# Will this change to a Trainium2 kernel pass its check?

The kernel runs 3 model parts in a row (internlm, longf, tinymoe) on the 8 cores of one Trainium2 chip. It is written with Tile and Bass and kept as a source tree under src/, which a build step joins into one file. The check builds it, runs it in the instruction-level simulator with the race detector on, and compares the outputs with a reference. The source before the change passes.

## The change

~~~diff
--- a/src/common/norms.py
+++ b/src/common/norms.py
@@ -10,17 +10,18 @@
     for n in range(parts):
         nc.vector.bn_stats(scratch[:, 6 * n : 6 * n + 6], z[:, n * size : (n + 1) * size])
     nc.vector.bn_aggr(out, scratch[:, : 6 * parts])
-def spread(nc, out, z, mean, root, shift):
-    nc.vector.scalar_tensor_tensor(shift, mean, -1.0, root, ALU.mult, ALU.mult)
-    nc.scalar.activation(out, z, FN.Identity, bias=shift, scale=root)
 def layer_norm(nc, out, z, gain, bias, eps, scratch, wide, half):
-    rows = z.shape[0]
+    rows, size = z.shape[0], z.shape[-1] // 2
     stats, mine, root, shift = (scratch[:rows, a:b] for a, b in ((0, 12), (12, 14), (14, 15), (15, 16)))
     row_stats(nc, mine, z, stats)
     inverse_root(nc, root, mine[:, 1:2], eps, half[:rows, :])
-    spread(nc, wide, z, mine[:, 0:1], root, shift)
-    nc.vector.tensor_tensor(wide, wide, gain, ALU.mult)
-    nc.vector.tensor_tensor(out, wide, bias, ALU.add)
+    nc.vector.scalar_tensor_tensor(shift, mine[:, 0:1], -1.0, root, ALU.mult, ALU.mult)
+    parts = [slice(n * size, (n + 1) * size) for n in range(2)]
+    for part in parts:
+        nc.scalar.activation(wide[:, part], z[:, part], FN.Identity, bias=shift, scale=root)
+    for part in parts:
+        nc.vector.tensor_tensor(wide[:, part], wide[:, part], gain[:, part], ALU.mult)
+        nc.vector.tensor_tensor(out[:, part], wide[:, part], bias[:, part], ALU.add)
 def layer_norm_pairs(nc, out, z, gain, bias, eps, scratch, wide, half):
     stats, mine, other, total = scratch[:, 0:6], scratch[:, 6:8], scratch[:, 8:10], scratch[:, 10:12]
     gap, square, var, root, mean, shift = (scratch[:, n : n + 1] for n in range(12, 18))
@@ -33,13 +34,14 @@
     nc.vector.scalar_tensor_tensor(var, total[:, 1:2], 0.5, square, ALU.mult, ALU.add)
     inverse_root(nc, root, var, eps, half)
     nc.vector.tensor_single_scalar(mean, total[:, 0:1], 0.5, ALU.mult)
-    spread(nc, wide, z, mean, root, shift)
+    nc.vector.scalar_tensor_tensor(shift, mean, -1.0, root, ALU.mult, ALU.mult)
+    nc.scalar.activation(wide, z, FN.Identity, bias=shift, scale=root)
     for h in range(2):
         rows, columns = slice(64 * h, 64 * h + 64), slice(z.shape[-1] * h, z.shape[-1] * (h + 1))
         nc.vector.tensor_tensor(wide[rows], wide[rows], gain[rows, columns], ALU.mult)
         nc.vector.tensor_tensor(out[rows], wide[rows], bias[rows, columns], ALU.add)
-def add_parts(nc, out, parts):
-    nc.vector.tensor_tensor(parts[:, 0:4, :], parts[:, 0:4, :], parts[:, 4:8, :], ALU.add)
-    nc.vector.tensor_tensor(parts[:, 0:2, :], parts[:, 0:2, :], parts[:, 2:4, :], ALU.add)
-    nc.vector.tensor_tensor(out, parts[:, 0, :], parts[:, 1, :], ALU.add)
+def add_parts(engine, out, parts):
+    engine.tensor_tensor(parts[:, 0:4, :], parts[:, 0:4, :], parts[:, 4:8, :], ALU.add)
+    engine.tensor_tensor(parts[:, 0:2, :], parts[:, 0:2, :], parts[:, 2:4, :], ALU.add)
+    engine.tensor_tensor(out, parts[:, 0, :], parts[:, 1, :], ALU.add)
 
--- a/src/longf/near.py
+++ b/src/longf/near.py
@@ -56,7 +56,7 @@
         copy(k.nc, engine, part[:], plan.near_down[:, columns])
         link.gather(parts[:], part[:], "R t c -> S t R c")
 def finish(k, plan):
-    for columns, parts in zip(COLUMNS, plan.near_parts):
-        add_parts(k.nc, plan.near_sum[:, columns], parts[:])
+    for columns, parts, engine in zip(COLUMNS, plan.near_parts, (k.nc.vector, k.nc.gpsimd)):
+        add_parts(engine, plan.near_sum[:, columns], parts[:])
     norm(k, plan, plan.near_y[:], plan.near_sum[:], "m")
 
--- a/src/longf/own.py
+++ b/src/longf/own.py
@@ -37,7 +37,7 @@
 def scatter_parts(link, plan):
     link.scatter(plan.parts[:], plan.part[:].rearrange("p r s t -> p r (s t)"), "R p S c -> S p R c")
 def finish(k, link, plan):
-    add_parts(k.nc, plan.total[:].rearrange("p s t -> p (s t)"), plan.parts[:])
+    add_parts(k.nc.vector, plan.total[:].rearrange("p s t -> p (s t)"), plan.parts[:])
     bank = k.lone.take("flip", [P, BLOCKS, P], BF16)
     for s in range(STEPS):
         h, b = divmod(s, BLOCKS)
--- a/src/longf/plan.py
+++ b/src/longf/plan.py
@@ -17,24 +17,25 @@
         self._near(k)
         self._own(k)
     def _attention(self, k):
-        s = k.area(WORK, WORK_END)
-        self.xT = s.ring("x2T", [P, STEPS, P], BF16, 2, "attn2")
+        s = k.area(EARLY, LATE)
+        self.weights = s.ring("weights2", [P, 3, P], BF16, 4, "attn2-crit2")
+        self.weightsT = s.ring("weights2T", [P, 3, P], BF16, 4, "attn2-crit2")
         self.qkv = s.take("qkv2", [P, TILES, QKV], BF16, "attn2-crit2")
         self.qkT = s.take("qk2T", [P, 2, TOKENS], BF16, "attn2-crit2")
+        s = k.area(WORK, WORK_END - 1760)
+        self.mix = s.take("mix2", [P, TOKENS], BF16, "attn2-ffn2")
+        self.mix_all = s.take("mix2_all", [P, CORES, OWN], BF16, "attn2-ffn2")
+        self.near_wide = s.take("near_wide", [NEAR, WIDTH], BF16, "crit2")
+        self.weighted, self.flipped = {}, {}
+    def _near(self, k):
+        s = k.area(LATE, LATE + 12_288)
+        self.xT = s.ring("x2T", [P, STEPS, P], BF16, 2, "attn2")
         self.small = s.ring("small2", [P, 4, HEADS], F32, 4, "attn2-crit2")
-        self.mix = s.take("mix2", [P, TOKENS], BF16, "attn2-ffn2")
         self.near_mix = s.take("near_mix", [P, NEAR], BF16, "attn2-crit2")
         self.near_mix_all = s.take("near_mix_all", [P, CORES, NEAR], BF16, "attn2-crit2")
-        self.mix_all = s.take("mix2_all", [P, CORES, OWN], BF16, "attn2-ffn2")
         self.near_mask = s.take("near_mask", [NEAR, NEAR_TILES * P], BF16, "attn2-crit2")
         self.picks = [s.take("pick", [P, NEAR], BF16, "attn2-crit2") for _ in range(2)]
         self.near_hidden = s.take("near_hidden", [P, HIDDEN_STEPS, NEAR], BF16, "crit2")
-        self.weighted, self.flipped = {}, {}
-    def _near(self, k):
-        s = k.area(EARLY, LATE)
-        self.weights = s.ring("weights2", [P, 3, P], BF16, 4, "attn2-crit2")
-        self.weightsT = s.ring("weights2T", [P, 3, P], BF16, 4, "attn2-crit2")
-        self.near_wide = s.take("near_wide", [NEAR, WIDTH], BF16, "crit2")
         self.near_mid = s.take("near_mid", [NEAR, WIDTH], BF16, "crit2")
         self.near_midT = s.take("near_midT", [P, STEPS, NEAR], BF16, "crit2")
         self.near_part = [s.take("near_part", [NEAR, width], BF16, "crit2") for width in NEAR_PARTS]
--- a/src/schedule.py
+++ b/src/schedule.py
@@ -44,7 +44,7 @@
         self.k.stream.load(loads, self.mark)
     def begin(self):
         self.load(loads1.first_loads(self.k, self.one))
-        self.connect([t[:] for t in self.one.mix_all + self.one.y_all], 2 * TILES1)
+        self.connect([t[:] for t in self.one.mix_all[:-1] + self.one.y_all[:-1]], 2 * (TILES1 - 1))
     def internlm(self):
         k, p = self.k, self.one
         return {
@@ -66,7 +66,8 @@
             tokens2.keep_rows(k, p, self.one, j)
             tokens2.flip_tokens(k, p, self.one, j)
         def near_links():
-            self.connect([t[:] for t in (p.near_mix_all, *p.near_parts)], 3, "near")
+            last = (self.one.mix_all[-1], self.one.y_all[-1])
+            self.connect([t[:] for t in (p.near_mix_all, *p.near_parts, *last)], 5, "near")
         def last_links():
             arrivals = (p.mix_all, p.midT_all, p.parts, self.three.parts, self.three.y_all)
             self.connect([t[:] for t in arrivals] + [p.y_rows[:, :]], 6, "last")
--- a/src/score.py
+++ b/src/score.py
@@ -4,19 +4,19 @@
 J20 T0 J21 K1 V0 J22 F3 S1 J23 R4 C
 J30 T1 J31 K2 V1 J32 F4 S2 J33
 J40 T2 J41 K3 V2 J42 S3 J43 y3 O1 T3
-K4 V3 g0 g1 g2 g3 S4 O2 O3 T4 V4 N
+K4 V3 O2 O0 S4 O3
 """
 CROSSING = """
-O0 X0 P0 H0 X1 P1 H1 O4 Q0 w0 y3
+X0 P0 H0 X1 P1 H1 Q0 N y2
 """
 LONGF = """
-X2 x1 U1@1 U2@1 U3@1 P2 H2 a0 n0 M B a1 a2 t0 v0 X3 P3 H3 y2
-n1 x2 E1@2 U4@2 U0@2 y4
-n2 n3 n4 w1 n5 t1 v1 w2 t2 v2 y2
-n6 Q1 w3 t3 v3 W o0
+X2 x1 U1@1 U2@1 U3@1 P2 H2 a0 n0 T4 a1 a2 V4 g0 g1
+n1 x2 E1@2 g2 g3 y2
+n2 n3 n4 n5 O4 B M w0 t0 v0 w1 X3 P3 H3 t1 v1
+n6 Q1 w2 x3 U4@3 U0@3 Y0@3 E2@3 w3 t2 v2 y4 t3 v3 W o0
 """
 TINYMOE = """
-m0 x3 Y0@3 E2@3 m1 L0 m2 A0 Y1 Y2 L1 D0 A1 E3 Y3 o1 L2 D1 A2 E4 Y4 o2 D2 L3 A3 D3
-u0 u1 u2 d0 d1 d2 d3 d4 d5 o3 L4 A4 D4 Z0 o4 Z1 Z2
+m0 m1 L0 m2 A0 Y1 Y2 L1 o1 D0 A1 E3 Y3 L2 o2 D1 A2 E4 Y4 D2
+u0 u1 u2 d0 d1 d2 d3 d4 d5 o3 L3 A3 D3 L4 A4 D4 Z0 o4 Z1 Z2
 """
 
--- a/src/tinymoe/plan.py
+++ b/src/tinymoe/plan.py
@@ -6,7 +6,7 @@
 PLACES = (
     (A, "attn1-moe", A + 2 * MATRIX, "attn1-moe"),
     (B, "load-moe", B + 2 * MATRIX, "load-moe"),
-    (C + MATRIX, "attn2-moe", C, "moe"),
+    (C + MATRIX, "ffn2-moe", C, "moe"),
     (A, "moe2", A + 2 * MATRIX, "moe2"),
     (B, "moe2", B + 2 * MATRIX, "moe2"),
 )
~~~

## Review

The diff moves longf tiles between areas named EARLY, LATE, WORK and WORK_END and changes a phase in PLACES. This look opens src/longf/plan.py, the file with most of the moved tiles. Which offsets and phases do its areas use, and which tiles lie beside the moved ones?

~~~text
$ cat -n src/longf/plan.py | sed -n '1,80p'
1	from src.common.arena import D, Ring
2	from src.common.memory import BIASES, EARLY, GATHERED, LATE, WEIGHTS2, WORK, WORK_END, X_OWN, Y_ALL
3	from src.common.types import BF16, CORES, F32, P
4	from src.longf.config import HALF, HEADS, HIDDEN_STEPS, NEAR, NEAR_PARTS, NEAR_TILES, NORMS, OWN, QKV, ROWS, STEPS, TILES, TOKENS, WIDTH
5	class Plan:
6	    def __init__(self, k):
7	        a = k.arena
8	        s = k.area(WEIGHTS2, X_OWN)
9	        self.w_qkv = s.take("w2_qkv", [P, STEPS, QKV], BF16, "load-attn2")
10	        self.w_o = s.take("w2_o", [P, STEPS, WIDTH], BF16, "load-ffn2")
11	        self.w_up = s.take("w2_up", [P, STEPS, HIDDEN_STEPS * P], BF16, "load-ffn2")
12	        self.w_down = s.take("w2_down", [P, HIDDEN_STEPS, WIDTH], BF16, "load-ffn2")
13	        s = k.area(BIASES, WORK)
14	        self.rows = s.take("rows", [ROWS, WIDTH], BF16, "load-ffn2")
15	        self.b_up = s.take("b_up", [HIDDEN_STEPS, P], BF16, "load-ffn2")
16	        self._attention(k)
17	        self._near(k)
18	        self._own(k)
19	    def _attention(self, k):
20	        s = k.area(WORK, WORK_END)
21	        self.xT = s.ring("x2T", [P, STEPS, P], BF16, 2, "attn2")
22	        self.qkv = s.take("qkv2", [P, TILES, QKV], BF16, "attn2-crit2")
23	        self.qkT = s.take("qk2T", [P, 2, TOKENS], BF16, "attn2-crit2")
24	        self.small = s.ring("small2", [P, 4, HEADS], F32, 4, "attn2-crit2")
25	        self.mix = s.take("mix2", [P, TOKENS], BF16, "attn2-ffn2")
26	        self.near_mix = s.take("near_mix", [P, NEAR], BF16, "attn2-crit2")
27	        self.near_mix_all = s.take("near_mix_all", [P, CORES, NEAR], BF16, "attn2-crit2")
28	        self.mix_all = s.take("mix2_all", [P, CORES, OWN], BF16, "attn2-ffn2")
29	        self.near_mask = s.take("near_mask", [NEAR, NEAR_TILES * P], BF16, "attn2-crit2")
30	        self.picks = [s.take("pick", [P, NEAR], BF16, "attn2-crit2") for _ in range(2)]
31	        self.near_hidden = s.take("near_hidden", [P, HIDDEN_STEPS, NEAR], BF16, "crit2")
32	        self.weighted, self.flipped = {}, {}
33	    def _near(self, k):
34	        s = k.area(EARLY, LATE)
35	        self.weights = s.ring("weights2", [P, 3, P], BF16, 4, "attn2-crit2")
36	        self.weightsT = s.ring("weights2T", [P, 3, P], BF16, 4, "attn2-crit2")
37	        self.near_wide = s.take("near_wide", [NEAR, WIDTH], BF16, "crit2")
38	        self.near_mid = s.take("near_mid", [NEAR, WIDTH], BF16, "crit2")
39	        self.near_midT = s.take("near_midT", [P, STEPS, NEAR], BF16, "crit2")
40	        self.near_part = [s.take("near_part", [NEAR, width], BF16, "crit2") for width in NEAR_PARTS]
41	        s = k.area(D + 1536, GATHERED)
42	        self.norms = s.take("norms", [P, len(NORMS), WIDTH], BF16, "attn2-ffn2")
43	        s = k.area(GATHERED, GATHERED + 12_288)
44	        self.near_parts = [s.take("near_parts", [NEAR, CORES, width], BF16, "attn2-crit2") for width in NEAR_PARTS]
45	        s = k.area(Y_ALL, Y_ALL + 4096)
46	        self.near_sum = s.take("near_sum", [NEAR, WIDTH], F32, "crit2")
47	        s = k.area(WORK_END - 1760, WORK_END)
48	        self.near_y = s.take("near_y", [NEAR, WIDTH], BF16, "crit2-out")
49	        self.scratch = s.ring("scratch2", [P, 24], F32, 2, "crit2-ffn2")
50	    def _own(self, k):
51	        s = k.area(Y_ALL + 12_288, BIASES)
52	        self.part = s.take("part2", [P, CORES, STEPS, OWN], BF16, "ffn2")
53	        self.mid = s.take("mid2", [P, HALF], BF16, "ffn2")
54	        self.midT = s.take("mid2T", [P, STEPS, OWN], BF16, "ffn2")
55	        s = k.area(X_OWN, Y_ALL)
56	        self.sum = s.take("sum2", [P, HALF], F32, "ffn2")
57	        self.total = s.take("total2", [P, STEPS, OWN], BF16, "ffn2")
58	        s = k.area(WEIGHTS2, WEIGHTS2 + 4608)
59	        self.hidden = s.take("hidden2", [P, HIDDEN_STEPS, TOKENS], BF16, "ffn2-out")
60	        self.wide = s.take("wide2", [P, HALF], BF16, "ffn2-out")
61	        self.y = s.take("y2", [P, HALF], BF16, "ffn2-out")
62	        s = k.area(GATHERED + 12_288, GATHERED + 20_480)
63	        self.midT_all = s.take("mid2T_all", [P, CORES, STEPS, OWN], BF16, "attn2-ffn2")
64	        self.x_own = s.take("x2_own", [P, HALF], BF16, "attn2-ffn2")
65	        self.biases = s.take("biases", [P, HIDDEN_STEPS + STEPS], BF16, "attn2-ffn2")
66	        self.eighth = s.take("b_down_eighth", [P, STEPS], F32, "attn2-ffn2")
67	        s = k.area(D + 28_672, D + 36_864)
68	        self.parts = s.take("parts2", [P, CORES, STEPS * OWN], BF16, "attn2-ffn2")
69	        self.x_rows = k.nc.dram_tensor("x2_rows", [TOKENS, WIDTH], BF16)
70	        self.y_rows = k.nc.dram_tensor("y2_rows", [TOKENS, WIDTH], BF16)
~~~

The areas in src/longf/plan.py use constants imported from src/common/memory.py at line 2. Their values were not in those lines, though the neighbouring tiles were. The moved tiles share areas by phase. What byte offsets do EARLY, LATE, WORK and WORK_END have in memory.py?

~~~text
$ cat -n src/common/memory.py | sed -n '1,60p'
1	from src.common.arena import C, D, END
2	from src.common.program import CONSTANTS_END
3	WEIGHTS2 = CONSTANTS_END
4	X_OWN = WEIGHTS2 + 23_040
5	Y_ALL = X_OWN + 2560
6	BIASES = Y_ALL + 5 * 4096
7	WORK = BIASES + 1792
8	WORK_END = END
9	EARLY = C
10	LATE = C + 12_288
11	GATHERED = D + 8192
~~~

EARLY is C, LATE is C + 12_288, WORK is BIASES + 1792 and WORK_END is END, so C, D and END come from src/common/arena.py by line 1. The absolute values are still missing. How does arena.py place tiles, and what do phase strings such as attn2-crit2 mean?

~~~text
$ cat -n src/common/arena.py | sed -n '1,80p'
1	from math import prod
2	from src.common.types import BYTES
3	SLOT = 36_864
4	A, B, C, D = (n * SLOT for n in range(4))
5	SMALL = 4 * SLOT
6	END = 212_800
7	BANK = 2048
8	PHASES = ("load", "attn1", "proj1", "attn2", "crit2", "ffn2", "moe", "moe2", "out")
9	def size_of(shape, dtype):
10	    return -(-prod(shape[1:]) * BYTES[dtype] // 32) * 32
11	class Arena:
12	    def __init__(self, tc, stack):
13	        self.pool = stack.enter_context(tc.sbuf_pool(name="arena", bufs=1))
14	        self.banks = stack.enter_context(tc.psum_pool(name="banks", bufs=1))
15	        self.spots = []
16	        self.count = 0
17	    def fresh(self, name):
18	        self.count += 1
19	        return f"{name}_{self.count}"
20	    def claim(self, name, at, size, life):
21	        first, last = (PHASES.index(x) for x in (life.split("-") * 2)[:2])
22	        assert at % 32 == 0 and at + size <= END, (name, at, size)
23	        for other, lo, hi, since, until in self.spots:
24	            clash = at < hi and lo < at + size and first <= until and since <= last
25	            assert not clash, f"{name} and {other} share bytes"
26	        self.spots.append((name, at, at + size, first, last))
27	    def put(self, name, shape, dtype, at):
28	        label = self.fresh(name)
29	        return self.pool.tile(list(shape), dtype, name=label, tag=label, offset=at)
30	    def sbuf(self, name, shape, dtype, at, life):
31	        self.claim(name, at, size_of(shape, dtype), life)
32	        return self.put(name, shape, dtype, at)
33	    def psum(self, name, shape, dtype, bank):
34	        assert bank + -(-prod(shape[1:]) * BYTES[dtype] // BANK) <= 8, name
35	        label = self.fresh(name)
36	        return self.banks.tile(list(shape), dtype, name=label, tag=label, offset=bank * BANK)
37	class Area:
38	    def __init__(self, arena, start, end):
39	        self.arena, self.at, self.end = arena, start, end
40	    def _room(self, name, shape, dtype, count=1):
41	        at = self.at
42	        self.at += size_of(shape, dtype) * count
43	        assert self.at <= self.end, f"{name} ends at {self.at}, past {self.end}"
44	        return at
45	    def take(self, name, shape, dtype, life):
46	        return self.arena.sbuf(name, shape, dtype, self._room(name, shape, dtype), life)
47	    def ring(self, name, shape, dtype, count, life):
48	        return Ring(self.arena, name, shape, dtype, self._room(name, shape, dtype, count), count, life)
49	class Banks:
50	    def __init__(self, arena, banks, width=1):
51	        self.arena, self.places, self.turn = arena, banks[::width], 0
52	    def take(self, name, shape, dtype):
53	        bank = self.places[self.turn % len(self.places)]
54	        self.turn += 1
55	        return self.arena.psum(name, shape, dtype, bank)
56	class Ring:
57	    def __init__(self, arena, name, shape, dtype, at, count, life):
58	        self.arena, self.name, self.shape, self.dtype, self.at, self.count, self.turn = arena, name, list(shape), dtype, at, count, 0
59	        self.size = size_of(shape, dtype)
60	        arena.claim(name, at, self.size * count, life)
61	    def take(self):
62	        at = self.at + self.size * (self.turn % self.count)
63	        self.turn += 1
64	        return self.arena.put(self.name, self.shape, self.dtype, at)
~~~

The diff changes PLACES in src/tinymoe/plan.py at C + MATRIX from attn2-moe to ffn2-moe, while in memory.py EARLY is C and LATE lies 12_288 above it. Which tiles use the PLACES slots, and which other tiles of that plan lie from C on?

~~~text
$ cat -n src/tinymoe/plan.py | sed -n '1,70p'
1	from src.common.arena import A, B, C, D
2	from src.common.memory import GATHERED, WORK, WORK_END, Y_ALL
3	from src.common.types import BF16, CORES, F32, P
4	from src.tinymoe.config import COLUMNS, EXPERTS, HIDDEN, HIDDEN_STEPS, SOURCE_WIDTH, STEPS, TOKENS, WIDTH
5	MATRIX = 12_288
6	PLACES = (
7	    (A, "attn1-moe", A + 2 * MATRIX, "attn1-moe"),
8	    (B, "load-moe", B + 2 * MATRIX, "load-moe"),
9	    (C + MATRIX, "attn2-moe", C, "moe"),
10	    (A, "moe2", A + 2 * MATRIX, "moe2"),
11	    (B, "moe2", B + 2 * MATRIX, "moe2"),
12	)
13	class Plan:
14	    def __init__(self, k):
15	        a = k.arena
16	        self.gate, self.up, self.down = [], [], []
17	        for lift, lift_life, lower, lower_life in PLACES:
18	            self.gate.append(a.sbuf("gate", [P, STEPS, HIDDEN], BF16, lift, lift_life))
19	            self.up.append(a.sbuf("up", [P, STEPS, HIDDEN], BF16, lift + MATRIX, lift_life))
20	            self.down.append(a.sbuf("down", [P, HIDDEN_STEPS, WIDTH], BF16, lower, lower_life))
21	        s = k.area(Y_ALL, Y_ALL + 12_288)
22	        self.hT = s.take("hT", [P, STEPS, TOKENS], BF16, "moe-moe2")
23	        self.root = s.take("root3", [P, TOKENS], F32, "moe-moe2")
24	        self.factor = s.take("factor", [P, EXPERTS, TOKENS], F32, "moe-moe2")
25	        self.gated = s.ring("gated", [P, HIDDEN_STEPS, TOKENS], F32, 2, "moe-moe2")
26	        self.lifted = s.ring("lifted", [P, HIDDEN_STEPS, TOKENS], F32, 2, "moe-moe2")
27	        self.hidden = s.ring("hidden3", [P, HIDDEN_STEPS, TOKENS], BF16, 2, "moe-moe2")
28	        s = k.area(WORK + 13_824, WORK_END - 1760)
29	        self.mean_square = s.take("mean_square3", [TOKENS, 1], F32, "moe")
30	        self.scale = s.take("scale3", [TOKENS, 1], F32, "moe")
31	        self.high = s.take("high", [TOKENS, 1], BF16, "moe")
32	        self.low = s.take("low", [TOKENS, 1], F32, "moe")
33	        self.scales = s.take("scales", [TOKENS, 2, TOKENS], BF16, "moe")
34	        self.junk = a.sbuf("junk3", [TOKENS, SOURCE_WIDTH], BF16, D, "moe")
35	        s = k.area(Y_ALL - 256, Y_ALL)
36	        self.gain = s.take("gain3", [P, STEPS // 2, 2], BF16, "attn2-moe2")
37	        self.gates = s.take("gates", [TOKENS, EXPERTS], BF16, "attn2-moe2")
38	        s = k.area(GATHERED, GATHERED + 12_288)
39	        self.parts = s.take("parts3", [TOKENS, CORES, COLUMNS], F32, "ffn2-out")
40	        self.y_all = s.take("y3_all", [TOKENS, CORES, COLUMNS], BF16, "ffn2-out")
41	        self.total = s.take("total3", [TOKENS, COLUMNS], BF16, "ffn2-out")
42	        self.part = a.sbuf("part3", [TOKENS, WIDTH], F32, C, "moe2-out")
~~~

Arena.claim (src/common/arena.py:20-26) checks overlaps by declared phase and does not order instructions; src/tinymoe/plan.py:9 puts gate of the third expert at C + MATRIX, which is LATE, and line 19 puts its up MATRIX higher. The diff moves tokens of src/score.py, such as E2@3. How does src/schedule.py map each token to work?

~~~text
$ cat -n src/schedule.py | sed -n '1,80p'
1	import re
2	from contextlib import ExitStack
3	from src import score
4	from src.common.exchange import exchange
5	from src.common.pe import keep_warm
6	from src.common.program import Program
7	from src.common.types import F32, P
8	from src.internlm import attention as attention1
9	from src.internlm import loads as loads1
10	from src.internlm import output as output1
11	from src.internlm import qkv as qkv1
12	from src.internlm import tokens as tokens1
13	from src.internlm.config import STEPS as STEPS1
14	from src.internlm.config import TILES as TILES1
15	from src.internlm.plan import Plan as Plan1
16	from src.longf import attention as attention2
17	from src.longf import loads as loads2
18	from src.longf import near, own
19	from src.longf import qkv as qkv2
20	from src.longf import tokens as tokens2
21	from src.longf.plan import Plan as Plan2
22	from src.tinymoe import experts as experts3
23	from src.tinymoe import loads as loads3
24	from src.tinymoe import output as output3
25	from src.tinymoe import tokens as tokens3
26	from src.tinymoe.plan import Plan as Plan3
27	QUARTER = STEPS1 // 4
28	class Schedule:
29	    def __init__(self, k):
30	        self.k, self.core, self.pool_core = k, k.nc.sync.partition_id(), k.nc.gpsimd.partition_id()
31	        self.one, self.two, self.three = Plan1(k), Plan2(k), Plan3(k)
32	        self.links = ExitStack()
33	        self.link = self.mark = None
34	        self.steps = self.internlm() | self.longf() | self.tinymoe()
35	    def connect(self, outs, sends, stream=None):
36	        self.links.close()
37	        self.link = self.links.enter_context(exchange(self.k.tc, outs, sends, stream))
38	    def play(self, words):
39	        for word in words.split():
40	            name, numbers, mark = re.fullmatch(r"([A-Za-z])(\d*)(?:@(\d+))?", word).groups()
41	            self.mark = mark and int(mark)
42	            self.steps[name](*map(int, numbers))
43	    def load(self, loads):
44	        self.k.stream.load(loads, self.mark)
45	    def begin(self):
46	        self.load(loads1.first_loads(self.k, self.one))
47	        self.connect([t[:] for t in self.one.mix_all + self.one.y_all], 2 * TILES1)
48	    def internlm(self):
49	        k, p = self.k, self.one
50	        return {
51	            "I": lambda: self.load(loads1.output_loads(k, p)),
52	            "R": lambda i: tokens1.statistics(k, p, i, self.pool_core),
53	            "F": lambda i: tokens1.flip_tokens(k, p, i),
54	            "G": lambda c: tokens1.fold_gain(k, p, c),
55	            "J": lambda i, q: qkv1.project(k, p, i, range(q * QUARTER, (q + 1) * QUARTER)),
56	            "K": lambda i: qkv1.flip_heads(k, p, i),
57	            "S": lambda i: attention1.weigh(k, p, i),
58	            "T": lambda i: attention1.flip_weights(k, p, i),
59	            "V": lambda i: attention1.mix_values(k, self.link, p, i),
60	            "O": lambda i: output1.project_out(k, self.link, p, i),
61	            "U": lambda i: output1.store_output(k, p, i),
62	        }
63	    def longf(self):
64	        k, p = self.k, self.two
65	        def flip_tokens(j):
66	            tokens2.keep_rows(k, p, self.one, j)
67	            tokens2.flip_tokens(k, p, self.one, j)
68	        def near_links():
69	            self.connect([t[:] for t in (p.near_mix_all, *p.near_parts)], 3, "near")
70	        def last_links():
71	            arrivals = (p.mix_all, p.midT_all, p.parts, self.three.parts, self.three.y_all)
72	            self.connect([t[:] for t in arrivals] + [p.y_rows[:, :]], 6, "last")
73	        group = attention2.near_group()
74	        tile = attention2.tile_group
75	        near_steps = (
76	            lambda: near.begin_projection(k, p, self.one),
77	            lambda: near.end_projection(k, p),
78	            lambda: near.flip_mid(k, p),
79	            lambda: near.lift(k, p),
80	            lambda: near.begin_lower(k, p),
~~~

The PLACES entry changed by the diff is known from src/tinymoe/plan.py:9, but the order of loads is not. The old src/score.py and the semaphore setup named by connect in the diff are still unseen. Where are scores, marks, connect and stream loads defined in src?

~~~text
$ grep -rnE '^[A-Z][0-9A-Za-z ]*( |@)[A-Za-z0-9@ ]*$|def (connect|load|mark|area|split|gather|scatter|wait|keep|copy|norm|take)|semaphore|class ' src
src/tinymoe/output.py:12:def scatter(link, plan):
src/tinymoe/output.py:14:def gather(k, link, plan):
src/tinymoe/plan.py:13:class Plan:
src/score.py:2:R0 F0 G0 R1 I G1 b r E0 J00 J01 F1 J02 J03 R2
src/score.py:4:J20 T0 J21 K1 V0 J22 F3 S1 J23 R4 C
src/score.py:5:J30 T1 J31 K2 V1 J32 F4 S2 J33
src/score.py:6:J40 T2 J41 K3 V2 J42 S3 J43 y3 O1 T3
src/score.py:7:K4 V3 g0 g1 g2 g3 S4 O2 O3 T4 V4 N
src/score.py:10:O0 X0 P0 H0 X1 P1 H1 O4 Q0 w0 y3
src/score.py:13:X2 x1 U1@1 U2@1 U3@1 P2 H2 a0 n0 M B a1 a2 t0 v0 X3 P3 H3 y2
src/schedule.py:28:class Schedule:
src/schedule.py:35:    def connect(self, outs, sends, stream=None):
src/schedule.py:43:    def load(self, loads):
src/internlm/plan.py:6:class Plan:
src/common/arena.py:11:class Arena:
src/common/arena.py:37:class Area:
src/common/arena.py:45:    def take(self, name, shape, dtype, life):
src/common/arena.py:49:class Banks:
src/common/arena.py:52:    def take(self, name, shape, dtype):
src/common/arena.py:56:class Ring:
src/common/arena.py:61:    def take(self):
src/common/stream.py:5:class Load:
src/common/stream.py:10:class Stream:
src/common/stream.py:13:        self.hard = cycle([tc.alloc_semaphore(f"stream_{n}") for n in range(ring)])
src/common/stream.py:14:        self.soft = cycle([tc.alloc_semaphore(f"soft_{n}") for n in range(soft)])
src/common/stream.py:15:    def load(self, loads, mark=None):
src/common/order.py:2:class Marks:
src/common/order.py:5:    def mark(self, n):
src/common/evac.py:2:def copy(nc, engine, out, src):
src/common/consts.py:3:def keep(nc, tile, columns, compare, base, step, fill):
src/common/consts.py:7:class Consts:
src/common/exchange.py:3:class Exchange:
src/common/exchange.py:11:    def gather(self, out, src, pattern, **sizes):
src/common/exchange.py:13:    def scatter(self, out, src, pattern, **sizes):
src/common/pe.py:12:def keep_warm(nc, out, rows, count):
src/common/program.py:6:class Program:
src/common/program.py:25:    def area(self, start=CONSTANTS_END, end=END):
src/longf/tokens.py:7:def keep_rows(k, plan, before, j):
src/longf/near.py:30:def norm(k, plan, out, z, which):
src/longf/plan.py:5:class Plan:
(49 lines in all)
~~~

src/schedule.py:49-79 maps the first letters, connect closes the old links first, and marks go to k.stream.load. The grep gave src/common/stream.py, order.py and exchange.py as their definitions; the remaining letters are unread. What do N, M, B, E, Y, a, g, t, v, n, w and x do?

~~~text
$ cat -n src/schedule.py | sed -n '80,159p'
80	            lambda: near.begin_lower(k, p),
81	            lambda: near.lower(k, self.link, p),
82	            lambda: near.finish(k, p),
83	        )
84	        near_attention = (
85	            lambda: attention2.weigh(k, p, group),
86	            lambda: attention2.flip_weights(k, p, group),
87	            lambda: (attention2.mix_values(k, p, group, p.near_mix[:]), attention2.gather_near(self.link, p)),
88	        )
89	        own_steps = (
90	            lambda: attention2.scatter_own(self.link, p),
91	            lambda: own.project(k, p),
92	            lambda: own.gather_mid(k, self.link, p),
93	            lambda: own.scatter_parts(self.link, p),
94	            lambda: (own.finish(k, self.link, p), own.store_output(k, p)),
95	        )
96	        return {
97	            "x": lambda n: k.marks.mark(n),
98	            "C": lambda: k.consts.late(),
99	            "y": lambda n: keep_warm(k.nc, k.flips.take("warm", [P, 512], F32)[:], p.w_o[:, 0, 0:512], 2 * n),
100	            "N": lambda: near.constants(k, p),
101	            "g": lambda n: near.spread_norm(k, p, n),
102	            "X": flip_tokens,
103	            "P": lambda j: qkv2.project(k, p, j),
104	            "H": lambda j: qkv2.flip_heads(k, p, j),
105	            "Q": lambda n: (near_links, last_links)[n](),
106	            "q": lambda: self.load(loads2.head_loads(k, p, self.pool_core)),
107	            "b": lambda: self.load(loads2.bias_loads(k, p, self.core)),
108	            "r": lambda: self.load(loads2.row_loads(k, p)),
109	            "B": lambda: self.load(loads2.step_bias_loads(k, p)),
110	            "W": lambda: self.load(loads2.own_loads(k, p, self.core)),
111	            "w": lambda j: attention2.weigh(k, p, tile(j)),
112	            "t": lambda j: attention2.flip_weights(k, p, tile(j)),
113	            "v": lambda j: attention2.mix_values(k, p, tile(j), p.mix[:, j * 128 : (j + 1) * 128]),
114	            "a": lambda n: near_attention[n](),
115	            "n": lambda n: near_steps[n](),
116	            "o": lambda n: own_steps[n](),
117	            "u": lambda f: own.lift(k, p, f),
118	            "d": lambda s: own.lower(k, p, s),
119	        }
120	    def tinymoe(self):
121	        k, p = self.k, self.three
122	        rows = self.two.near_y[:]
123	        sums, hidden = {}, {}
124	        def lift(x):
125	            sums[x] = experts3.lift(k, p, x)
126	        def gate(x):
127	            hidden[x] = experts3.gate(k, p, x, sums[x])
128	        def lower(x):
129	            if x == 0:
130	                self.sums = experts3.output_banks(k)
131	            experts3.lower(k, p, x, hidden[x], self.sums)
132	        token_steps = (
133	            lambda: tokens3.flip_tokens(k, p, rows),
134	            lambda: tokens3.scales(k, p, rows),
135	            lambda: tokens3.factors(k, p),
136	        )
137	        last_steps = (
138	            lambda: (output3.partial(k, p, self.sums, rows), output3.scatter(self.link, p)),
139	            lambda: output3.gather(k, self.link, p),
140	            lambda: output3.store(k, p),
141	        )
142	        return {
143	            "M": lambda: self.load(loads3.small_loads(k, p)),
144	            "E": lambda x: self.load(loads3.lift_loads(k, p, x)),
145	            "Y": lambda x: self.load(loads3.lower_loads(k, p, x)),
146	            "m": lambda n: token_steps[n](),
147	            "L": lift,
148	            "A": gate,
149	            "D": lower,
150	            "Z": lambda n: last_steps[n](),
151	        }
152	def run(tc, ins, outs, stack):
153	    with tc.manual_schedule():
154	        s = Schedule(Program(tc, ins, outs, stack))
155	        s.begin()
156	        for words in (score.INTERNLM, score.CROSSING, score.LONGF, score.TINYMOE):
157	            s.play(words)
158	        s.links.close()
~~~

src/schedule.py:144 makes E the lift loads, and 111 makes w the call attention2.weigh; the new score in the diff has E2@3 before w3. The diff moves small2 to LATE, where src/tinymoe/plan.py:9 puts that gate. What does src/longf/attention.py take from the small ring in weigh, and when?

~~~text
$ cat -n src/longf/attention.py | sed -n '1,75p'
1	from dataclasses import dataclass
2	from src.common.evac import copy
3	from src.common.pe import chain, flip
4	from src.common.softmax import softmax
5	from src.common.types import BF16, F32, P
6	from src.longf.config import HEAD, HEADS, NEAR, NEAR_TILES, SCALE, TILES
7	@dataclass(frozen=True)
8	class Group:
9	    queries: slice
10	    count: int
11	    keys: range
12	def near_group():
13	    return Group(slice(1, 2 * NEAR, 2), NEAR, range(NEAR_TILES))
14	def tile_group(j):
15	    return Group(slice(j * P, (j + 1) * P), P, range(max(0, j - 1), min(TILES, j + 2)))
16	def masks(k, plan, group):
17	    if group.count == NEAR:
18	        return [(0, plan.near_mask)]
19	    own = group.queries.start // P
20	    return [(n * P, k.consts.since if key < own else k.consts.upto) for n, key in enumerate(group.keys) if key != own]
21	def score(k, plan, group, h):
22	    width = len(group.keys) * P
23	    out = k.scores.take("score2", [group.count, width], F32)
24	    mine = slice(h * HEAD, (h + 1) * HEAD)
25	    keys = plan.qkT[mine, 1, group.keys[0] * P : (group.keys[-1] + 1) * P]
26	    k.nc.tensor.matmul(out[:], lhsT=plan.qkT[mine, 0, group.queries], rhs=keys, start=True, stop=False)
27	    adds = masks(k, plan, group)
28	    for last, (at, mask) in enumerate(adds, 1):
29	        pair = (k.consts.ident[: group.count, : group.count], mask[:])
30	        chain(k.nc, out[:, at : at + mask.shape[-1]], [pair], start=False, stop=last == len(adds))
31	    return out
32	def weigh(k, plan, group):
33	    scores = [score(k, plan, group, h)[:] for h in range(HEADS)]
34	    tiles = plan.weighted[group] = [plan.weights.take() for _ in range(HEADS)]
35	    flat = [t[: group.count].rearrange("t j r -> t (j r)")[:, : len(group.keys) * P] for t in tiles]
36	    softmax(k.nc, flat, scores, SCALE, plan.small.take()[: group.count])
37	def flip_weights(k, plan, group):
38	    turned = []
39	    for h, engine in enumerate(("dve", "act")):
40	        bank = k.flips.take("flip", [P, len(group.keys), group.count], BF16)
41	        weights = plan.weighted[group][h]
42	        flip(k.nc, bank, [weights[: group.count, n, :] for n in range(len(group.keys))], k.consts.ident)
43	        turned.append(plan.weightsT.take())
44	        copy(k.nc, engine, turned[h][:, : len(group.keys), : group.count], bank[:])
45	    plan.weighted[group] = turned
46	def mix_values(k, plan, group, out):
47	    sums = k.sums.take("mix2", [P, group.count], F32)
48	    for h in range(HEADS):
49	        at = 2 * HEADS * HEAD + h * HEAD
50	        turned = plan.weighted[group][h]
51	        pairs = [(plan.qkv[:, key, at : at + HEAD], turned[:, n, : group.count]) for n, key in enumerate(group.keys)]
52	        chain(k.nc, sums[h * HEAD : (h + 1) * HEAD, :], pairs)
53	    copy(k.nc, "act", out, sums[:])
54	def gather_near(link, plan):
55	    link.gather(plan.near_mix_all[:], plan.near_mix[:], "R e t -> S e R t")
56	def scatter_own(link, plan):
57	    link.scatter(plan.mix_all[:], plan.mix[:], "R e (S t) -> S e R t")
~~~

weigh takes a new small2 tile for each group at src/longf/attention.py:36, so w3 takes one after E2@3 in the new score. src/common/arena.py:27-29 puts it in the pool by offset alone. How do src/common/stream.py and the other files order loads with a mark?

~~~text
$ grep -rnE 'def lift_loads|def lower_loads|plan\.gate\[|plan\.up\[|plan\.down\[|Load\(|marks|mark\b|wait_|then_inc|add_dep|order|skip_|manual|small' src
src/tinymoe/experts.py:6:    for w in (plan.gate[x], plan.up[x]):
src/tinymoe/experts.py:24:            columns = plan.down[x][:, f, c * BANK_COLUMNS : (c + 1) * BANK_COLUMNS]
src/tinymoe/loads.py:4:def small_loads(k, plan):
src/tinymoe/loads.py:5:    yield Load(plan.gates, plan.gates[:], k.ins["tinymoe_gates"][:, :])
src/tinymoe/loads.py:6:    yield Load(plan.gain, plan.gain[:], k.ins["tinymoe_g_m"][:].rearrange("(s p b) -> p s b", p=P, b=2), "gpsimd")
src/tinymoe/loads.py:11:        yield Load(tile, out[:, rows, :], src[:, rows, :])
src/tinymoe/loads.py:12:def lift_loads(k, plan, x):
src/tinymoe/loads.py:13:    for name, tile in (("gate", plan.gate[x]), ("up", plan.up[x])):
src/tinymoe/loads.py:16:def lower_loads(k, plan, x):
src/tinymoe/loads.py:17:    tile = plan.down[x]
src/schedule.py:33:        self.link = self.mark = None
src/schedule.py:40:            name, numbers, mark = re.fullmatch(r"([A-Za-z])(\d*)(?:@(\d+))?", word).groups()
src/schedule.py:41:            self.mark = mark and int(mark)
src/schedule.py:44:        self.k.stream.load(loads, self.mark)
src/schedule.py:97:            "x": lambda n: k.marks.mark(n),
src/schedule.py:143:            "M": lambda: self.load(loads3.small_loads(k, p)),
src/schedule.py:153:    with tc.manual_schedule():
src/internlm/plan.py:37:        self.small = s.ring("small", [P, 4, QUERIES], F32, 4, "attn1")
src/internlm/attention.py:20:    softmax(k.nc, flat, scores, SCALE, plan.small.take()[:])
src/internlm/loads.py:8:        yield Load(tile, tile[:], src[:, c * size : (c + 1) * size, :])
src/internlm/loads.py:11:    x = [Load(plan.x[i], plan.x[i][:], k.ins["internlm_x"][i * P : (i + 1) * P, :], queues[i]) for i in range(TILES)]
src/internlm/loads.py:13:    yield Load(plan.gain, plan.gain[:], k.ins["internlm_g_a"][:].rearrange("(p s) -> p s", s=STEPS), "scalar")
src/internlm/loads.py:19:        yield Load(tile, tile[:], k.ins[f"internlm_{name}"][:, :].rearrange("(i p) e -> p i e", p=P), "gpsimd")
src/internlm/loads.py:22:    yield Load(plan.w_o, plan.w_o[:], src, "gpsimd")
src/internlm/qkv.py:15:            k.nc.tensor.matmul(out[:, at : at + width], lhsT=xT[:, s, :], rhs=rhs, start=start, stop=stop, skip_group_check=True)
src/common/stream.py:11:    def __init__(self, tc, marks, ring=24, soft=8):
src/common/stream.py:12:        self.tc, self.nc, self.marks, self.count = tc, tc.nc, marks, 0
src/common/stream.py:15:    def load(self, loads, mark=None):
src/common/stream.py:20:                if mark is not None:
src/common/stream.py:21:                    self.marks.hold(self.tc, self.tc.active_crit_inst, mark, "loads beside no urgent exchange")
src/common/stream.py:23:                    getattr(self.nc, load.queue).dma_start(out=load.out, in_=load.src).then_inc(sem, 16)
src/common/order.py:4:        self.nc, self.marks = nc, {}
src/common/order.py:5:    def mark(self, n):
src/common/order.py:6:        self.marks[n] = self.nc.tensor.nop()
src/common/order.py:9:        tc.add_manual_dep(instruction, self.marks[n].ins.name, info, reason=reason)
src/common/exchange.py:10:        self.handle.wait_inc(sem, got, acquire=[out])
src/common/program.py:3:from src.common.order import Marks
src/common/program.py:11:        self.marks = Marks(self.nc)
src/common/program.py:12:        self.stream = Stream(tc, self.marks)
src/common/softmax.py:2:def softmax(nc, weights, scores, scale, small):
(55 lines in all)
~~~

src/tinymoe/loads.py:12-13 makes E2 load plan.gate[2], whose place is src/tinymoe/plan.py:9; x3 only sets a tensor nop as a mark (src/common/order.py:6). A later small2 tile falls inside that gate. How does the library treat a tile accessed while another overlapping tile is still to be read?

~~~text
$ grep -rnE 'overlap|[Rr]elease.{0,60}(tile|slot|last|access)|first (access|use|write)|last (access|use|read)|deadlock' docs
(library or docs, not printed)
~~~

The look in docs pointed to docs/trainium-docs/programming-models/02-tile.md line 48, where tiles placed by offset may overlap and a first write waits for the last use of tiles written earlier on its bytes. Does that wait extend to an earlier written tile's later readers, as L2 likely reads gate[2] after w3 takes a small2 tile?

~~~text
$ cat -n docs/trainium-docs/programming-models/02-tile.md | sed -n '46,54p'
(library or docs, not printed)
~~~

Yes: 02-tile.md says that a first write waits for the last use of tiles written earlier on its bytes. The small2 tile of w3 would wait on readers of gate[2], and t3 stands before L2. How does the softmax that src/common/softmax.py:2 defines use small, and do the weights depend on it?

~~~text
$ cat -n src/common/softmax.py | sed -n '1,40p'
1	from src.common.types import ALU, FN, FREE
2	def softmax(nc, weights, scores, scale, small):
3	    low, bias, total, inverse = (small[:, n, :] for n in range(4))
4	    for n, score in enumerate(scores):
5	        nc.vector.reduce_max(low[:, n : n + 1], score, axis=FREE, negate=True)
6	    nc.vector.tensor_single_scalar(bias, low, scale, ALU.mult)
7	    for n, score in enumerate(scores):
8	        one = slice(n, n + 1)
9	        nc.scalar.activation(weights[n], score, FN.Exp, bias=bias[:, one], scale=scale, accum_out=total[:, one])
10	    nc.vector.reciprocal(inverse, total)
11	    for n in range(len(scores)):
12	        nc.vector.tensor_scalar_mul(weights[n], weights[n], inverse[:, n : n + 1])
~~~

Softmax lines 5-12 make the vector engine write small first and derive the weights from it, so t3 depends on that write while L2 is later in the order. The near exchange counts, the spread_norm order and the near-area loads were not opened. Does the check report a cycle between w3 and the last use of gate[2]?

## Verdict

1. The change moves small2 from WORK to the area at LATE and the phase of gate[2] to ffn2-moe; the new score plays E2@3 before w3.
2. LATE = C + 12_288 (memory.py:9-10). PLACES puts gate[2] at C + MATRIX, MATRIX = 12_288, so both start at LATE. The area ends at LATE + 12_288, so small2 lies inside gate[2].
3. Before, small2 lay in WORK and E2@3 followed all of LONGF. Arena.claim (arena.py:20-26) compares declared phases: attn2-crit2 and ffn2-moe pass, but w3 takes a small2 tile in the order after E2 (attention.py:36).
4. The Tile page says a first write to a tile placed by offset waits for the last use of tiles written earlier on its bytes. E2 writes gate[2] first; experts.py:6 reads plan.gate[x], for x = 2 in L2.
5. softmax.py:5 writes low in small on nc.vector; the weights depend on it (lines 9-12). t3 flips those weights ahead of L2 under manual_schedule (schedule.py:153). The write waits for L2, and L2 stands behind t3 (the flips likely run on the tensor engine, like L2). This cycle weighs most.
6. weights2 stays below LATE by its area and down[2] is loaded by Y2 after v3, so that pair is ordered by the score.
7. Open: the near exchange with five sends, the split norm and add_parts on gpsimd, g0-g3 and N in later places, the WORK tiles beside model one; their code was not read. They weigh less.

Forecast: deadlock.

## The check

~~~text
tile_stack_internlm_longf_tinymoe.py: 36 modules, 1149 lines
E   concourse.bass_interp.DeadlockException: Deadlock detected!
E   Tile small2_283_1567 (needed by I-1568, InstTensorReduce from src/common/softmax.py:5) is waiting for a slot of tag 'small2_283' (without tag= or offset=, a tile's tag is its name) of pool 'arena' (bufs=1); live tiles on the bytes of that tag's free slots: gate_82_196.
E   If tiles on the same bytes must be live at the same time, give one of them other bytes, for example with offset= or a larger ring window.
Core 0 deadlocked waiting for tile slot small2_283_1567 (space=SB, bytes=4096, tag=Some("small2_283_arena_97")) in I-1568
(cores stuck: [0]; every core's waits and its program are in check.log)
1 failed
~~~

## Finding the cause

The message confirms the cycle: small2 of softmax.py:5 waits for the bytes of the live gate tile. The look asks where small2 could lie instead without delaying E2: which tiles does src/internlm/plan.py keep at C and in WORK, and in which phases?

~~~text
$ cat -n src/internlm/plan.py | sed -n '1,75p'
1	from src.common.arena import A, C, D, Ring
2	from src.common.memory import BIASES, GATHERED, WORK, WORK_END, X_OWN, Y_ALL
3	from src.common.types import BF16, CORES, F32, P
4	from src.internlm.config import CHUNKS, COLUMNS, HEAD, QUERIES, STEPS, TILES, TURNED, WEIGHTS, WIDTH
5	ORDER = (1, 2, 3, 4, 0)
6	class Plan:
7	    def __init__(self, k):
8	        a = k.arena
9	        tiles = range(TILES)
10	        self.x = [a.sbuf("x", [P, WIDTH], BF16, C + 4096 * i, "load-attn1") for i in tiles]
11	        size, at, self.w = STEPS // CHUNKS, C + 20_480, []
12	        for c in range(CHUNKS):
13	            self.w.append([])
14	            for name, width in WEIGHTS:
15	                self.w[c].append(a.sbuf(name, [P, size, width], BF16, at, "load-attn1"))
16	                at += size * width * 2
17	        self.xT = Ring(a, "xT", [P, STEPS, P], BF16, D, 2, "attn1")
18	        self.mix_all = [a.sbuf("mix_all", [P, CORES, QUERIES, P], BF16, GATHERED + 4096 * i, "load-proj1") for i in tiles]
19	        self.w_o = a.sbuf("w_o", [P, CORES, QUERIES, COLUMNS], BF16, D + 28_672, "load-proj1")
20	        self.y = Ring(a, "y", [P, COLUMNS], BF16, D, 3, "proj1-attn2")
21	        self.x_own = a.sbuf("x_own", [P, TILES, COLUMNS], BF16, X_OWN, "load-proj1")
22	        self.y_all = [a.sbuf("y_all", [P, CORES, COLUMNS], BF16, Y_ALL + 4096 * ORDER.index(i), "load-attn2") for i in tiles]
23	        self.junk = Ring(a, "junk", [P, WIDTH], BF16, A + 24_576, 1, "load")
24	        s = k.area(WORK, WORK_END)
25	        self.gain = s.take("gain", [P, STEPS], BF16, "load-attn1")
26	        self.cos = s.take("cos", [P, TILES, HEAD // 2], BF16, "load-attn1")
27	        self.sin = s.take("sin", [P, TILES, HEAD // 2], BF16, "load-attn1")
28	        self.root = s.take("root", [P, TILES], F32, "load-attn1")
29	        self.mean_square = s.take("mean_square", [P, TILES], F32, "load-attn1")
30	        self.raw = s.ring("raw", [P, TURNED, HEAD], BF16, 1, "attn1")
31	        self.qk = s.ring("qk", [P, TURNED, HEAD], BF16, 1, "attn1")
32	        self.part = s.ring("part", [P, 2, TURNED, HEAD], BF16, 1, "attn1")
33	        self.qkT = s.take("qkT", [P, TILES, TURNED, P], BF16, "attn1")
34	        self.v = s.take("v", [P, TILES, HEAD], BF16, "attn1")
35	        self.weights = s.ring("weights", [P, TILES, P], BF16, 2, "attn1")
36	        self.weightsT = s.ring("weightsT", [P, TILES, QUERIES, P], BF16, 1, "attn1")
37	        self.small = s.ring("small", [P, 4, QUERIES], F32, 4, "attn1")
38	        self.mix = s.ring("mix", [P, QUERIES, P], BF16, 3, "attn1")
39	        self.flipped, self.projected, self.heads, self.weighted = {}, {}, {}, {}
~~~

The place of small2 depends on the free bytes beside weights2, weights2T, qkv2 and qk2T between EARLY and LATE in src/longf/plan.py. Which values do the sizes QKV, TOKENS, TILES, HEADS, OWN, WIDTH and NEAR have?

~~~text
$ grep -rnE '^[A-Z_, ]+ = ' src
src/tinymoe/tokens.py:5:SOURCE_STEPS = SOURCE_WIDTH // P
src/tinymoe/config.py:1:TOKENS = 96
src/tinymoe/config.py:2:WIDTH = 1536
src/tinymoe/config.py:3:SOURCE_WIDTH = 768
src/tinymoe/config.py:4:EXPERTS = 5
src/tinymoe/config.py:5:HIDDEN = 512
src/tinymoe/config.py:6:STEPS = WIDTH // 128
src/tinymoe/config.py:7:HIDDEN_STEPS = HIDDEN // 128
src/tinymoe/config.py:8:COLUMNS = WIDTH // 8
src/tinymoe/config.py:9:BANK_COLUMNS = 512
src/tinymoe/config.py:10:EPS = 1e-6
src/tinymoe/plan.py:5:MATRIX = 12_288
src/tinymoe/plan.py:6:PLACES = (
src/tinymoe/loads.py:3:PIECES = 2
src/main.py:3:EIGHT = ("core_a", "core_b", "hbm")
src/score.py:1:INTERNLM = """
src/score.py:9:CROSSING = """
src/score.py:12:LONGF = """
src/score.py:18:TINYMOE = """
src/schedule.py:27:QUARTER = STEPS1 // 4
src/internlm/tokens.py:7:HALF = STEPS // 2
src/internlm/config.py:1:TOKENS = 640
src/internlm/config.py:2:WIDTH = 2048
src/internlm/config.py:3:TILES = TOKENS // 128
src/internlm/config.py:4:EPS = 1e-6
src/internlm/config.py:5:SCALE = 0.088388348
src/internlm/config.py:6:HEAD = 128
src/internlm/config.py:7:QUERIES = 2
src/internlm/config.py:8:STEPS = WIDTH // 128
src/internlm/config.py:9:TURNED = QUERIES + 1
src/internlm/config.py:10:QKV = (QUERIES + 2) * HEAD
src/internlm/config.py:11:WEIGHTS = (("w_q", QUERIES * HEAD), ("w_k", HEAD), ("w_v", HEAD))
src/internlm/config.py:12:CHUNKS = 2
src/internlm/config.py:13:COLUMNS = 256
src/internlm/plan.py:5:ORDER = (1, 2, 3, 4, 0)
src/internlm/attention.py:6:BANK_TILES = 4
src/common/arena.py:3:SLOT = 36_864
src/common/arena.py:4:A, B, C, D = (n * SLOT for n in range(4))
src/common/arena.py:5:SMALL = 4 * SLOT
src/common/arena.py:6:END = 212_800
(93 lines in all)
~~~

The score decides which longf and internlm steps stand on each side of E2@3 and Y2. Which accesses to tiles between EARLY and WORK_END come after the third expert's loads?

~~~text
$ cat -n src/score.py | sed -n '1,22p'
1	INTERNLM = """
2	R0 F0 G0 R1 I G1 b r E0 J00 J01 F1 J02 J03 R2
3	q J10 J11 K0 J12 F2 S0 J13 R3
4	J20 T0 J21 K1 V0 J22 F3 S1 J23 R4 C
5	J30 T1 J31 K2 V1 J32 F4 S2 J33
6	J40 T2 J41 K3 V2 J42 S3 J43 y3 O1 T3
7	K4 V3 O2 O0 S4 O3
8	"""
9	CROSSING = """
10	X0 P0 H0 X1 P1 H1 Q0 N y2
11	"""
12	LONGF = """
13	X2 x1 U1@1 U2@1 U3@1 P2 H2 a0 n0 T4 a1 a2 V4 g0 g1
14	n1 x2 E1@2 g2 g3 y2
15	n2 n3 n4 n5 O4 B M w0 t0 v0 w1 X3 P3 H3 t1 v1
16	n6 Q1 w2 x3 U4@3 U0@3 Y0@3 E2@3 w3 t2 v2 y4 t3 v3 W o0
17	"""
18	TINYMOE = """
19	m0 m1 L0 m2 A0 Y1 Y2 L1 o1 D0 A1 E3 Y3 L2 o2 D1 A2 E4 Y4 D2
20	u0 u1 u2 d0 d1 d2 d3 d4 d5 o3 L3 A3 D3 L4 A4 D4 Z0 o4 Z1 Z2
21	"""
~~~

In WORK, src/internlm/plan.py:24-38 keeps tiles of phase attn1, and at C it keeps x until attn1; the score puts Y2 after w3, t3 and v3, so bytes below LATE stay free for small2. The cut grep did not print the longf sizes. Which values does src/longf/config.py give?

~~~text
$ grep -rnE = src/longf/config.py
1:TOKENS = 512
2:WIDTH = 768
3:TILES = TOKENS // 128
4:HEAD = 64
5:HEADS = 2
6:WORKERS = 6
7:STEPS = WIDTH // 128
8:QKV = 3 * HEADS * HEAD
9:HIDDEN = 3072
10:HIDDEN_STEPS = HIDDEN // 8 // 128
11:OWN = TOKENS // 8
12:HALF = WIDTH // 2
13:SCALE = 0.125
14:EPS = 1e-5
15:WINDOW = 128
16:FIRST_TILE = 1
17:SOURCE_CORES = 3
18:NEAR = 96
19:NEAR_TILES = 3
20:NEAR_PARTS = (512, 256)
21:NORMS = ("g_a", "b_a", "g_m", "b_m")
22:ROW_QKV, ROW_O, ROW_DOWN, ROW_NORMS = 0, 1, 2, 3
23:ROWS = ROW_NORMS + len(NORMS)
~~~

Other tiles moved to LATE could have the same fault as small2 if w3 or a later step touches them after E2@3. Which near tiles do the steps of src/longf/near.py read or write, and up to which step?

~~~text
$ cat -n src/longf/near.py | sed -n '1,64p'
1	from src.common.consts import MASKED, keep
2	from src.common.evac import copy
3	from src.common.norms import add_parts, layer_norm
4	from src.common.pe import chain, cut, flip
5	from src.common.types import ALU, BF16, F32, FN, P
6	from src.longf.config import EPS, HIDDEN_STEPS, NEAR, NEAR_PARTS, NORMS, ROW_DOWN, ROW_NORMS, ROW_O, ROWS, STEPS, WIDTH, WINDOW, WORKERS
7	from src.longf.tokens import rows_of
8	COLUMNS = (slice(0, NEAR_PARTS[0]), slice(NEAR_PARTS[0], WIDTH))
9	BANKS = [NEAR, 2 * NEAR_PARTS[0]]
10	def constants(k, plan):
11	    nc = k.nc
12	    for n, pick in enumerate(plan.picks):
13	        nc.gpsimd.memset(pick[:], 1.0)
14	        keep(nc, pick[:], -2, ALU.is_equal, n * P - 1, 1, 0.0)
15	    nc.gpsimd.memset(plan.near_mask[:], 0.0)
16	    keep(nc, plan.near_mask[:], 1, ALU.is_ge, WINDOW - 1, -2, MASKED)
17	    keep(nc, plan.near_mask[:], -1, ALU.is_ge, WINDOW + 1, 2, MASKED)
18	def wide_chain(k, out, pairs, start, stop, banks=COLUMNS):
19	    for columns in banks:
20	        chain(k.nc, out[:, columns], [(lhsT, rhs[:, columns]) for lhsT, rhs in pairs], start=start, stop=stop)
21	def begin_projection(k, plan, before):
22	    out = plan.near_out = k.near.take("near_out", BANKS, F32)
23	    bias = (k.consts.row(ROW_O, ROWS, NEAR), plan.rows[:])
24	    wide_chain(k, out, [bias, *((pick[:], rows_of(before, n)) for n, pick in enumerate(plan.picks))], True, False)
25	def spread_norm(k, plan, n):
26	    for columns, engine in zip(COLUMNS, ("act", "dve")):
27	        out = k.sums.take("spread", [P, columns.stop - columns.start], F32)
28	        chain(k.nc, out[:], [(k.consts.row(ROW_NORMS + n, ROWS, P), plan.rows[:, columns])])
29	        copy(k.nc, engine, plan.norms[:, n, columns], out[:])
30	def norm(k, plan, out, z, which):
31	    gain, bias = (plan.norms[:NEAR, NORMS.index(f"{x}_{which}"), :] for x in "gb")
32	    layer_norm(k.nc, out, z, gain, bias, EPS, plan.scratch.take(), plan.near_wide[:], k.consts.half[:])
33	def end_projection(k, plan):
34	    wide_chain(k, plan.near_out, [(plan.near_mix_all[:, r, :], plan.w_o[:, r, :]) for r in range(WORKERS)], False, True)
35	    norm(k, plan, plan.near_mid[:], plan.near_out[:, 0:WIDTH], "a")
36	def flip_mid(k, plan):
37	    bank = k.flips.take("flip", [P, STEPS, NEAR], BF16)
38	    flip(k.nc, bank, cut(plan.near_mid[:]), k.consts.ident)
39	    copy(k.nc, "dve", plan.near_midT[:], bank[:])
40	def lift(k, plan):
41	    bank = k.sums.take("near_hidden", [P, HIDDEN_STEPS, NEAR], F32)
42	    ones = k.consts.ident[0:HIDDEN_STEPS, 0:HIDDEN_STEPS].unsqueeze(2).to_broadcast([HIDDEN_STEPS, HIDDEN_STEPS, NEAR])
43	    k.nc.tensor.matmul(bank[:], lhsT=plan.b_up[:], rhs=ones, start=True, stop=False)
44	    for f in range(HIDDEN_STEPS):
45	        pairs = [(plan.w_up[:, s, f * P : (f + 1) * P], plan.near_midT[:, s, :]) for s in range(STEPS)]
46	        chain(k.nc, bank[:, f, :], pairs, start=False, stop=f == HIDDEN_STEPS - 1)
47	    k.nc.scalar.activation(plan.near_hidden[:], bank[:], FN.Gelu_apprx_tanh)
48	def begin_lower(k, plan):
49	    out = plan.near_down = k.near.take("near_down", BANKS, F32)
50	    bias = (k.consts.row(ROW_DOWN, ROWS, NEAR, k.consts.eighth), plan.rows[:])
51	    wide_chain(k, out, [bias, (k.consts.eighth[:NEAR, :NEAR], plan.near_mid[:])], True, False)
52	def lower(k, link, plan):
53	    pairs = [(plan.near_hidden[:, f, :], plan.w_down[:, f, :]) for f in range(HIDDEN_STEPS)]
54	    for columns, part, parts, engine in zip(COLUMNS, plan.near_part, plan.near_parts, ("act", "dve")):
55	        wide_chain(k, plan.near_down, pairs, False, True, [columns])
56	        copy(k.nc, engine, part[:], plan.near_down[:, columns])
57	        link.gather(parts[:], part[:], "R t c -> S t R c")
58	def finish(k, plan):
59	    for columns, parts, engine in zip(COLUMNS, plan.near_parts, (k.nc.vector, k.nc.gpsimd)):
60	        add_parts(engine, plan.near_sum[:, columns], parts[:])
61	    norm(k, plan, plan.near_y[:], plan.near_sum[:], "m")
~~~

Of the tiles in the area at LATE, src/longf/near.py uses picks, near_mask, near_mix_all, near_hidden, near_mid, near_midT and near_part, in N and the steps n0 to n5, and the score puts all of these before E2@3. The longf sizes give EARLY to LATE 3072 + 3072 for the weights rings, 3072 for qkv2 and 2048 for qk2T: 11_264 of 12_288 bytes. Does the kernel pass with the 128 bytes of small2 there?

The message says that small2, first written by softmax.py:5, waits for the bytes of a live gate tile. The change moved the small2 ring to the area at LATE, where gate[2] begins (src/tinymoe/plan.py:9), and src/score.py:16 now plays E2@3 before w3. E2 writes gate[2]; w3 then takes a new small2 tile (attention.py:36), whose first write must wait for the last use of gate[2], in L2. L2 comes after t3, which needs the weights that this softmax makes, so the waits form a cycle. The claim check misses it, since it compares declared phases. Between EARLY and LATE 11_264 of 12_288 bytes are taken, so the 4 * 32 bytes of small2 fit there; Y2 loads down[2] onto that area only after w3.

~~~diff
--- a/src/longf/plan.py
+++ b/src/longf/plan.py
@@ -22,6 +22,7 @@
         self.weightsT = s.ring("weights2T", [P, 3, P], BF16, 4, "attn2-crit2")
         self.qkv = s.take("qkv2", [P, TILES, QKV], BF16, "attn2-crit2")
         self.qkT = s.take("qk2T", [P, 2, TOKENS], BF16, "attn2-crit2")
+        self.small = s.ring("small2", [P, 4, HEADS], F32, 4, "attn2-crit2")
         s = k.area(WORK, WORK_END - 1760)
         self.mix = s.take("mix2", [P, TOKENS], BF16, "attn2-ffn2")
         self.mix_all = s.take("mix2_all", [P, CORES, OWN], BF16, "attn2-ffn2")
@@ -30,7 +31,6 @@
     def _near(self, k):
         s = k.area(LATE, LATE + 12_288)
         self.xT = s.ring("x2T", [P, STEPS, P], BF16, 2, "attn2")
-        self.small = s.ring("small2", [P, 4, HEADS], F32, 4, "attn2-crit2")
         self.near_mix = s.take("near_mix", [P, NEAR], BF16, "attn2-crit2")
         self.near_mix_all = s.take("near_mix_all", [P, CORES, NEAR], BF16, "attn2-crit2")
         self.near_mask = s.take("near_mask", [NEAR, NEAR_TILES * P], BF16, "attn2-crit2")
~~~

The build should no longer report small2 waiting on gate, because w3 writes bytes below LATE while E2 fills bytes from LATE on. The check likely passes with E2@3 still before w3; the near exchange with five sends was not read and is the remaining risk.

~~~text
tile_stack_internlm_longf_tinymoe.py: 36 modules, 1149 lines
Relative error of output 0 in the simulator: 3.731e-03
Relative error of output 1 in the simulator: 7.224e-03
Relative error of output 2 in the simulator: 8.281e-03
1 passed
~~~

The fix was run again with one part left out at a time (lines of the changed kernel):
- src/longf/plan.py:25: needed; without it: E   AttributeError: 'longf_plan__Plan' object has no attribute 'small'
- src/longf/plan.py:33: needed; without it: E   concourse.bass_interp.DeadlockException: Deadlock detected!

## Why

The change put the small2 ring of src/longf/plan.py on bytes of gate[2] (src/tinymoe/plan.py:9) and played E2@3, which loads gate[2], before w3. In w3, src/common/softmax.py:5 first writes a new small2 tile. By 02-tile.md, the first write of a tile placed by offset is held back until earlier-written tiles on those bytes are used for the last time. L2 reads gate[2] after t3, and t3 needs that softmax's weights. The build reported small2 waiting on a live gate tile. With small2 below LATE and E2@3 still before w3, the check passed; with the ring at LATE left in, a deadlock returned. No run changed the order alone.

The build deadlocked with small2 on gate[2]'s bytes and w3 played between E2 and L2; both versions that passed kept small2 off those bytes.

Read before the verdict: src/longf/plan.py:1-80, src/common/memory.py:1-60, src/common/arena.py:1-80, src/tinymoe/plan.py:1-70, src/schedule.py:1-80, src/schedule.py:80-159, src/longf/attention.py:1-75, docs/trainium-docs/programming-models/02-tile.md:46-54, src/common/softmax.py:1-40.
